# Will this change to a Trainium2 kernel pass its check?

The kernel runs 3 model parts in a row (gemma1b, dsv2, olmo1) on the 8 cores of one Trainium2 chip. It is written with Tile and Bass and kept as a source tree under src/, which a build step joins into one file. The check builds it, runs it in the instruction-level simulator with the race detector on, and compares the outputs with a reference. The source before the change passes.

## The change

~~~diff
--- a/src/common/lanes.py
+++ b/src/common/lanes.py
@@ -9,7 +9,8 @@
     def done(self, inst):
         inst.then_inc(self.sem, 1)
         self.count += 1
-        return Mark(self.sem, self.count)
+        self.last = Mark(self.sem, self.count)
+        return self.last
     def wait(self, *marks):
         want = {}
         for m in flat(marks):
--- a/src/common/stream.py
+++ b/src/common/stream.py
@@ -1,4 +1,6 @@
 from src.common.lanes import Mark
+def tiles(dram, k0, k1, p=128):
+    return dram[p * k0 : p * k1, :].rearrange("(k p) c -> p k c", p=p)
 class Stream:
     def __init__(self, k, depth=16):
         self.k, self.depth, self.count = k, depth, 0
--- a/src/dsv2/fold.py
+++ b/src/dsv2/fold.py
@@ -13,7 +13,7 @@
         sb.put("fold", [128, 384], F32, "D", LAST - 1536)
     dest, raw, n = sb[f"d_{what}"], sb[f"d_{what}_raw"], {"wkv": 192, "wq": 384}[what]
     temp = sb["fold"][:, 0:n]
-    dve.wait(k.m[f"d_{what}_raw"], k.m["gains1"], k.m.get("folded"))
+    dve.wait(k.m.get(f"d_{what}_raw"), k.m.get(("loaded", f"d_{what}_raw")), k.m["gains1"], k.m.get("folded"))
     if j < 7:
         a = ts(dve, temp, raw[:, j + 9, :], g[:, j + 9 : j + 10], ALU.mult)
         dve.wait(a)
@@ -24,7 +24,7 @@
             a = ts(dve, out, src, g[:, j : j + 1], ALU.mult)
     k.m["folded"] = k.m[f"d_{what}"] = a
 def fold_lift(k):
-    k.dve.wait(k.m["d_lift_raw"], k.m["gains1"])
+    k.dve.wait(k.m["loaded", "d_lift"], k.m["gains1"])
     for j in range(4):
         k.m["d_lift"] = ts(k.dve, k.sb["d_lift"][:, j, :], k.sb["d_lift"][:, j, :], k.g["d_c"][:, j : j + 1], ALU.mult)
 def turn_tables(k, bank):
--- a/src/dsv2/inputs.py
+++ b/src/dsv2/inputs.py
@@ -1,32 +1,31 @@
 import concourse.bass as bass
 from src.common.consts import Batch
 from src.common.kit import BF
+from src.common.stream import tiles
 from src.dsv2.config import FF, HIDDEN, PAD
 def load_small(k):
     batch = Batch(k, k.pool, "dsv2_small")
     for name in ("cos", "sin"):
         batch.load(k.sb.tiny(f"d_{name}", [128, 2, 32], BF)[:], k.ins[f"dsv2_{name}"].rearrange("(i p) c -> p i c", p=128))
     k.m["dsv2_small"] = batch.mark()
-def _tiles(k, name):
-    return k.ins[f"dsv2_{name}"].rearrange("(k p) c -> p k c", p=128)
 def load_kv(k, after=()):
-    kv, raw = _tiles(k, "w_kv"), k.sb["d_wkv_raw"]
+    kv, raw = tiles(k.ins["dsv2_w_kv"], 0, 16), k.sb["d_wkv_raw"]
     k.m["d_wkv_raw"] = [k.stream.load(raw[:, :, 0:128], kv[:, :, bass.ds((k.sp_pid // 2) * 128, 128)], after),
                         k.stream.load(raw[:, :, 128:192], kv[:, :, 512:576])]
-def load_queries(k, after=()):
-    k.m["d_wq_raw"] = k.stream.load(k.sb["d_wq_raw"][:], _tiles(k, "w_q"), after)
-    k.m["d_lift_raw"] = k.stream.load(k.sb["d_lift"][:], _tiles(k, "w_lift"))
-def load_wo(k, after=()):
-    k.m["d_wo"] = k.stream.load(k.sb["d_wo"][:], _tiles(k, "w_o"), after)
-def load_up(k, name, part, after):
-    out, tiles = k.sb[f"d_{name}"][:, 0 : 16 * FF].rearrange("p (k c) -> p k c", k=16), slice(8 * part, 8 * part + 8)
-    k.m.setdefault(f"d_{name}", []).append(k.stream.load(out[:, tiles, :], _tiles(k, f"w_{name}")[:, tiles, :], after))
+def load_tiles(k, name, k0, k1, after=()):
+    out = {"w_q": "d_wq_raw", "w_lift": "d_lift", "w_o": "d_wo"}[name]
+    k.m.setdefault(("loaded", out), []).append(k.stream.load(k.sb[out][:, k0:k1, :], tiles(k.ins[f"dsv2_{name}"], k0, k1), after))
+def load_up(k, name, k0, k1, after):
+    out = k.sb[f"d_{name}"][:, FF * k0 : FF * k1].rearrange("p (k c) -> p k c", c=FF)
+    k.m.setdefault(f"d_{name}", []).append(k.stream.load(out, tiles(k.ins[f"dsv2_w_{name}"], k0, k1), after))
 def pad(k, after):
     k.pool.wait(after)
     for name in ("d_gate", "d_up"):
         k.m["d_pad"] = k.pool.done(k.nc.gpsimd.memset(k.sb[name][:, 16 * FF : 16 * FF + PAD], 0.0))
-def load_down(k, after):
-    down, n = k.ins["dsv2_w_down"], HIDDEN[-1][1]
-    k.m["d_down"] = [k.stream.load(k.sb["d_down"][:, 0:5, :], down[0:640, :].rearrange("(k p) c -> p k c", p=128), after),
-                     k.stream.load(k.sb["d_down"][0:n, 5, :], down[640:684, :])]
+def load_down(k, k0, k1, after):
+    down, n, full = k.ins["dsv2_w_down"], HIDDEN[-1][1], min(k1, 5)
+    if k0 < full:
+        k.m.setdefault("d_down", []).append(k.stream.load(k.sb["d_down"][:, k0:full, :], tiles(down, k0, full), after))
+    if k1 == 6:
+        k.m.setdefault("d_down", []).append(k.stream.load(k.sb["d_down"][0:n, 5, :], down[640:684, :], after))
 
--- a/src/dsv2/mlp.py
+++ b/src/dsv2/mlp.py
@@ -25,6 +25,24 @@
     a = k.banks.free[bank] = tt(k.dve, sb["d_b"][0:size, slot, 0:n], k.banks.acc(bank, size, n), sb["r2"][0:size, c0 : c0 + n], ALU.mult)
     k.dve.wait(a, k.m["d_a free", slot])
     k.m["d_s free", slot] = k.m["d_hid", g, j] = tt(k.dve, sb["d_hid"][0:size, j, c0 : c0 + n], sb["d_s"][0:size, slot, 0:n], sb["d_b"][0:size, slot, 0:n], ALU.mult)
+def down_first(k, i, half, bank, on_act):
+    sb, (c0, n) = k.sb, GROUPS[0]
+    y = k.banks.acc(bank, 128, 4 * n).rearrange("p (s t) -> p s t", s=4)
+    k.pe.wait(k.m["d_down"], k.banks.free[bank])
+    for s in range(4):
+        m = 2 * (4 * half + s) + i
+        for j, (_, size) in enumerate(HIDDEN):
+            k.pe.wait(k.m["d_hid", 0, j])
+            t = mm(k, y[:, s, :], sb["d_down"][0:size, j, 128 * m : 128 * m + 128], sb["d_hid"][0:size, j, c0 : c0 + n], j == 0, j == 5,
+                   mark=j == 5)
+    lane, src = k.act if on_act else k.dve, sb["d_y_src0"]
+    lane.wait(t)
+    out = src[:, 4 * half : 4 * half + 4, i, :]
+    k.banks.free[bank] = act_copy(k, out, y) if on_act else copy(k.dve, out, y)
+    k.m["d_y part", half] = k.banks.free[bank]
+    if half:
+        k.m["d_y", 0, i] = k.exchange.scatter(sb["d_y_dst0"][:, :, i, :], src[:, :, i, :], "R p S t -> S p R t",
+                                              after=[k.m["d_y part", 0], k.m["d_y part", 1]])
 def down_tile(k, g, i, s, bank, on_act):
     sb, (c0, n) = k.sb, GROUPS[g]
     src, dst, m = sb[f"d_y_src{g}"], sb[f"d_y_dst{g}"], 2 * s + i
--- a/src/dsv2/out.py
+++ b/src/dsv2/out.py
@@ -5,7 +5,7 @@
 from src.dsv2.config import YT
 def w_o(k, banks, h):
     sb = k.sb
-    k.pe.wait(k.m["d_mix", h], k.m["d_wo"])
+    k.pe.wait(k.m["d_mix", h], k.m["loaded", "d_wo"])
     for m in (0, 1):
         k.pe.wait(k.banks.free[banks[m]] if h == 0 else None)
         for r in range(8):
--- a/src/gemma1b/inputs.py
+++ b/src/gemma1b/inputs.py
@@ -1,6 +1,7 @@
 import numpy as np
 import concourse.bass as bass
 from src.common.consts import NEVER, Batch, inline
+from src.common.stream import tiles
 from src.gemma1b.config import FF, HIDDEN, KT, PAD, WINDOW
 def masks():
     out = []
@@ -8,38 +9,36 @@
         gap = np.arange(p, 384, 2)[:, None] - np.arange(384)[None, :]
         out.append(np.where((gap >= 0) & (gap < WINDOW), 0.0, NEVER))
     return np.stack(out, axis=1)
-def _tiles(k, name):
-    return k.ins[f"gemma1b_{name}"].rearrange("(k p) c -> p k c", p=128)
 def load_x(k):
     x, cols = k.ins["gemma1b_x"].rearrange("(i p) d -> p i d", p=128), [slice(384 * i, 384 * i + 384) for i in range(3)]
     k.m["x"] = [k.stream.load(k.sb["x_tok"][:, :, c], x[:, :, c]) for c in cols]
+    k.m["cos"] = [k.stream.load(k.sb[name][:], k.ins[f"gemma1b_{name}"].rearrange("(i p) d -> p i d", p=128)) for name in ("cos", "sin")]
 def load_qkv(k):
     for name, cols in (("w_k", slice(0, 256)), ("w_q", slice(512, 768)), ("w_v", slice(256, 512))):
-        k.m[name] = k.stream.load(k.sb["w_qkv"][:, :, cols], _tiles(k, name))
+        k.m[name] = k.stream.load(k.sb["w_qkv"][:, :, cols], tiles(k.ins[f"gemma1b_{name}"], 0, KT))
 def load_out(k):
     rows, x48 = k.ins["gemma1b_x"], k.sb["x48"]
     k.m["x48"] = [k.stream.load(x48[0:32, :], rows[bass.ds(k.sp_pid * 32, 32), :]), k.stream.load(x48[32:48, :], rows[bass.ds(k.sp_pid * 16 + 256, 16), :])]
-    k.m["w_o"] = k.stream.load(k.sb["w_o"][:], _tiles(k, "w_o"))
-def hidden(k, name):
-    return k.sb[name][:, 0 : KT * FF].rearrange("p (k c) -> p k c", k=KT)
-def load_mlp(k, name, after=()):
-    if name != "w_down":
-        k.m[name] = k.stream.load(hidden(k, name), _tiles(k, name), after)
-        return
+    k.m["w_o"] = k.stream.load(k.sb["w_o"][:], tiles(k.ins["gemma1b_w_o"], 0, 8))
+def load_up(k, name, k0, k1, after=()):
+    out = k.sb[name][:, FF * k0 : FF * k1].rearrange("p (k c) -> p k c", c=FF)
+    k.m.setdefault(name, []).append(k.stream.load(out, tiles(k.ins[f"gemma1b_{name}"], k0, k1), after))
+def load_down(k, k0, k1, after=()):
     down, n = k.ins["gemma1b_w_down"], HIDDEN[-1][1]
-    k.m["w_down"] = [k.stream.load(k.sb["w_down"][:, 0:6, :], down[0:768, :].rearrange("(k p) c -> p k c", p=128), after),
-                     k.stream.load(k.sb["w_down"][0:n, 6, :], down[768:864, :])]
+    full = min(k1, 6)
+    if k0 < full:
+        k.m.setdefault("w_down", []).append(k.stream.load(k.sb["w_down"][:, k0:full, :], tiles(down, k0, full), after))
+    if k1 == 7:
+        k.m.setdefault("w_down", []).append(k.stream.load(k.sb["w_down"][0:n, 6, :], down[768:864, :], after))
 def pad(k):
     for name in ("w_gate", "w_up"):
         k.m["pad"] = k.pool.done(k.nc.gpsimd.memset(k.sb[name][:, KT * FF : KT * FF + PAD], 0.0))
 def load_small(k):
     sb = k.sb
-    a, c = Batch(k, k.act, "gemma_cos"), Batch(k, k.act, "gemma_own")
-    for name in ("cos", "sin"):
-        a.load(sb[name][:], k.ins[f"gemma1b_{name}"].rearrange("(i p) d -> p i d", p=128))
+    a, c = Batch(k, k.act, "gemma_gains"), Batch(k, k.act, "gemma_own")
     for i, name in enumerate(("g_kn", "g_qn")):
         a.load(sb["head_gains"][0:1, 256 * i : 256 * i + 256], k.ins[f"gemma1b_{name}"].rearrange("(a c) -> a c", a=1))
-    k.m["cos"] = a.mark()
+    k.m["g_n"] = a.mark()
     own, mask = bass.ds(k.act_pid % 2, 1), inline(k, "gemma_mask", masks())
     for name in ("cos", "sin"):
         src, t = k.ins[f"gemma1b_{name}"].rearrange("(i two) d -> i two d", two=2), sb[f"{name}_q"]
--- a/src/gemma1b/mlp.py
+++ b/src/gemma1b/mlp.py
@@ -31,6 +31,7 @@
     lane.wait(t)
     e = k.banks.free[bank] = act_copy(k, out, y) if on_act else copy(k.dve, out, y)
     k.m.setdefault(("y parts", g), []).append(e)
+    k.m[f"y{g} parts"] = k.pe.last
     if m % 3 == 2:
         part = slice(m - 2, m + 1)
         k.m["y", g, m // 3] = k.exchange.scatter(dst[:, :, part, :], src[:, :, part, :], "R p S k t -> S p R k t", after=k.m["y parts", g])
--- a/src/gemma1b/tables.py
+++ b/src/gemma1b/tables.py
@@ -1,7 +1,7 @@
 from src.common.kit import ALU
 from src.common.ops import mm, tt
 def spread_gains(k, bank):
-    k.pe.wait(k.m["cos"], k.m["ones"], k.banks.free[bank])
+    k.pe.wait(k.m["g_n"], k.m["ones"], k.banks.free[bank])
     k.m["head gains"] = mm(k, k.banks.acc(bank, 128, 512), k.sb["ones"][0:1, :], k.sb["head_gains"][0:1, :], True, True, mark=True)
 def build(k, what, bank, part=None):
     sb, dve = k.sb, k.dve
--- a/src/olmo1/attend.py
+++ b/src/olmo1/attend.py
@@ -47,7 +47,7 @@
     k.m["o_new v"] = k.banks.free[new_bank] = tt(k.dve, sb["o_qxk"][:], sb["o_vT"][:], w, ALU.mult)
 def mix(k, first, last, bank):
     sb, out = k.sb, k.banks.acc(bank, 128, PAIRS)
-    k.pe.wait(k.m["o_pT"], k.m["o_v", 0], k.m["o_v", 1], k.m["o_v", 2], k.banks.free[bank] if first == 0 else None)
+    k.pe.wait(k.m["o_pT"], k.m["o_v"], k.banks.free[bank] if first == 0 else None)
     for pair in range(first, last):
         v = sb["o_v0"][:, pair, :] if pair < 64 else sb["o_v1"][:, pair - 64, :]
         t = mm(k, out[:, pair : pair + 1], v, sb["o_pT"][:, pair : pair + 1], True, True, mark=pair == last - 1)
--- a/src/olmo1/inputs.py
+++ b/src/olmo1/inputs.py
@@ -1,13 +1,15 @@
+from src.common.stream import tiles
 from src.olmo1.config import CHUNK
 def load_keys(k, chunk, after):
     h, b = divmod(CHUNK * chunk, 48)
     k.m["keys", chunk] = k.stream.load(k.sb["o_keys"][:, chunk % 2], k.ins["olmo1_k_past"][b : b + CHUNK, h, :, :].rearrange("b s e -> s b e"), after)
-def load_projection(k, i, after):
-    name = "qkv"[i]
-    k.m["o_w raw", i] = k.stream.load(k.sb["o_w"][:, :, 256 * i : 256 * i + 256], k.ins[f"olmo1_w_{name}"].rearrange("(k p) c -> p k c", p=128), after)
+def load_projection(k, i, k0, k1, after):
+    out, name = k.sb["o_w"][:, k0:k1, 256 * i : 256 * i + 256], "qkv"[i]
+    k.m.setdefault(("o_w", i), []).append(k.stream.load(out, tiles(k.ins[f"olmo1_w_{name}"], k0, k1), after))
 def load_values(k, part, after):
-    h, b0, b1, out = ((0, 0, 48, k.sb["o_v0"][:, 0:48, :]), (1, 0, 16, k.sb["o_v0"][:, 48:64, :]), (1, 16, 48, k.sb["o_v1"][:]))[part]
-    k.m["o_v", part] = k.stream.load(out, k.ins["olmo1_v_past"][b0:b1, h, :, :].rearrange("b s e -> s b e"), after)
+    h, b = divmod(CHUNK * part, 48)
+    out = k.sb["o_v0"][:, CHUNK * part : CHUNK * part + CHUNK, :] if part < 4 else k.sb["o_v1"][:, CHUNK * (part - 4) : CHUNK * (part - 3), :]
+    k.m.setdefault("o_v", []).append(k.stream.load(out, k.ins["olmo1_v_past"][b : b + CHUNK, h, :, :].rearrange("b s e -> s b e"), after))
 def load_wo(k, after):
-    k.m["o_wo"] = k.stream.load(k.sb["o_wo"][:], k.ins["olmo1_w_o"].rearrange("(k p) c -> p k c", p=128), after)
+    k.m["o_wo"] = k.stream.load(k.sb["o_wo"][:], tiles(k.ins["olmo1_w_o"], 0, 16), after)
 
--- a/src/olmo1/plan.py
+++ b/src/olmo1/plan.py
@@ -5,7 +5,8 @@
     at = row("C", 0, ("o_v0", [128, 64, 128], BF), ("y1T", [128, 8, 2, 48], BF), ("o_c", [128, 16, 48], BF), ("o_sq", [128, 16, 48], BF),
              ("o_mix", [128, 8, 2, 48], BF))
     assert at <= 22656
-    row("C", 22656, ("o_keys", [128, 2, 16, 128], BF))
+    row("C", 0, ("o_keys", [128, 2, 16, 128], BF))
+    row("D", 30208, ("o_cg", [128, 16, 48], BF))
     at = row("D", 32768, ("o_v1", [128, 32, 128], BF), ("o_qk", [128, 4, 48], BF), ("o_vT", [128, 96], F32), ("o_q", [128, 96], BF),
              ("o_qxk", [128, 96], F32), ("o_s", [128, 96], F32))
     assert at <= 43712
--- a/src/olmo1/project.py
+++ b/src/olmo1/project.py
@@ -1,5 +1,5 @@
 from src.common.kit import ALU, BF, F32
-from src.common.norms import column_sums, over_tiles, squares
+from src.common.norms import column_sums, over_tiles, over_tokens, squares
 from src.common.ops import copy, mm, rsqrt, stt, ts, tt
 def prepare(k):
     sb, dve = k.sb, k.dve
@@ -9,11 +9,6 @@
     dve.wait(a)
     k.m["o_rot"] = stt(dve, sb.tiny("o_rot", [128, 128], BF)[:], k.c["swap128"], k.g["sin"], temp[:], ALU.mult, ALU.add)
     k.m["ones_f"] = k.pool.done(k.nc.gpsimd.memset(sb.tiny("ones_f", [128, 1], F32)[:], 1.0))
-def fold(k, i):
-    k.dve.wait(k.m["o_w raw", i], k.m["gains1"])
-    for j in range(16):
-        w = k.sb["o_w"][:, j, 256 * i : 256 * i + 256]
-        k.m["o_w", i] = ts(k.dve, w, w, k.g["o_a"][:, j : j + 1], ALU.mult)
 def send(k):
     k.m["y1T"] = k.exchange.gather(k.sb["y1T"][:], k.sb["y1b"][:, :, 0:48], "R p m t -> S p R m t", after=[k.m["y1b", 0, 0], k.m["y1b", 0, 1]])
 def center(k, bank):
@@ -21,13 +16,15 @@
     mean, t = column_sums(k, bank, [y[:, j, :] for j in range(16)], sb["over2048"][:], [k.m["y1T"], k.m["over2048"]])
     k.dve.wait(k.m["y1T"], t)
     k.m["o_c"] = k.banks.free[bank] = tt(k.dve, sb["o_c"][:], y, over_tiles(mean, 16), ALU.subtract)
+    k.dve.wait(k.m["o_c"])
+    k.m["o_cg"] = tt(k.dve, sb["o_cg"][:], sb["o_c"][:], over_tokens(k.g["o_a"], 48), ALU.mult)
     k.m["o_sq"] = squares(k, sb["o_c"][:], k.m["o_c"], sb["o_sq"][:])
 def project(k, i, bank):
     out = k.banks.acc(bank, 128, 288).rearrange("p (t b) -> p t b", t=6)
-    k.pe.wait(k.m["o_c"], k.m["o_w", i], k.banks.free[bank] if i == 0 else None)
+    k.pe.wait(k.m["o_cg"], k.m["o_w", i], k.banks.free[bank] if i == 0 else None)
     for part in (2 * i, 2 * i + 1):
         for j in range(16):
-            k.m["o_qkv"] = mm(k, out[:, part, :], k.sb["o_w"][:, j, 128 * part : 128 * part + 128], k.sb["o_c"][:, j, :], j == 0, j == 15, mark=j == 15)
+            k.m["o_qkv"] = mm(k, out[:, part, :], k.sb["o_w"][:, j, 128 * part : 128 * part + 128], k.sb["o_cg"][:, j, :], j == 0, j == 15, mark=j == 15)
 def token_scales(k, bank):
     sb = k.sb
     scale = sb.tiny("o_scale", [128, 48], F32)
--- a/src/schedule.py
+++ b/src/schedule.py
@@ -19,8 +19,8 @@
     act_tables.use(k, "exp")
     inputs.load_qkv(k)
     inputs.load_out(k)
-    inputs.load_mlp(k, "w_gate")
-    inputs.load_mlp(k, "w_up")
+    for k0 in (0, 3, 6):
+        inputs.load_up(k, "w_gate", k0, k0 + 3)
     inputs.pad(k)
     consts.load_second(k)
     d_inputs.load_small(k)
@@ -28,35 +28,37 @@
     consts.turn_gains(k, 0, 7)
     turn_x.turn_tile(k, 0)
     turn_x.turn_tile(k, 1)
-    tables.spread_gains(k, 7)
     for kt in range(2, 9):
         turn_x.turn_tile(k, kt)
         qkv.keys(k, kt - 2)
-        if kt in (3, 5, 7, 8):
-            tables.build(k, "k", 7, (3, 5, 7, 8).index(kt))
-        if kt in (4, 6, 8):
-            turn_x.token_squares(k, (4, 6, 8).index(kt))
+        if kt in (3, 5):
+            turn_x.token_squares(k, (3, 5).index(kt))
+    turn_x.token_squares(k, 2)
     qkv.keys(k, 7)
     qkv.keys(k, 8)
     turn_x.token_scales(k)
     qkv.project(k, "q", 0)
+    tables.spread_gains(k, 1)
+    tables.build(k, "k", 1)
     qkv.rotate(k, "k", 0, 0)
     qkv.project(k, "q", 1)
     qkv.rotate(k, "k", 1, 1)
     qkv.turn_rotated(k, "k", 0, 0)
-    tables.build(k, "q", 7)
+    tables.build(k, "q", 1)
     qkv.project(k, "v", 0)
     qkv.rotate(k, "k", 2, 0)
     qkv.turn_rotated(k, "k", 1, 1)
     qkv.rotate(k, "q", 0, 1)
     qkv.values(k, 0)
     qkv.project(k, "v", 1)
+    inputs.load_up(k, "w_up", 0, 3, k.pe.last)
     qkv.turn_rotated(k, "k", 2, 0)
     qkv.rotate(k, "q", 1, 0)
     qkv.turn_rotated(k, "q", 0, 1)
     attend.scores(k, 0, 2)
     qkv.values(k, 1)
     qkv.project(k, "v", 2)
+    inputs.load_up(k, "w_up", 3, 6, k.pe.last)
     qkv.turn_rotated(k, "q", 1, 0)
     attend.scores(k, 1, 3)
     qkv.values(k, 2)
@@ -65,56 +67,62 @@
     attend.turn_probs(k, 1, 5)
     attend.mix(k, 7)
 def gemma1b_out(k):
-    inputs.load_mlp(k, "w_down", k.m["mix"].ready)
-    d_inputs.load_kv(k, [k.m["kr", "q", 1], k.m["xo"]])
     consts.turn_gains(k, 1, 6)
     fold.turn_tables(k, 7)
+    inputs.load_up(k, "w_up", 6, 9, k.m["mix"])
+    inputs.load_down(k, 0, 3)
     out.w_o(k, 0)
     out.residual(k, 0, 1, 0)
-    d_inputs.load_queries(k, k.m["hT", 0].ready)
     out.residual(k, 1, 6, 0)
     act_tables.use(k, "gelu")
 def gemma1b_mlp(k):
     done = [k.m["x1", 1], k.m["y_attn"]]
-    d_inputs.load_wo(k)
-    for name in ("gate", "up"):
-        for part in (0, 1):
-            d_inputs.load_up(k, name, part, done)
+    paced = (
+        lambda after: (inputs.load_down(k, 3, 7, after),),
+        lambda after: (d_inputs.load_kv(k, [after, k.m["kr", "q", 1], k.m["xo"]]),),
+        lambda after: (d_inputs.load_tiles(k, "w_q", 0, 8, after),),
+        lambda after: (d_inputs.load_tiles(k, "w_q", 8, 16, after),),
+        lambda after: (d_inputs.load_tiles(k, "w_lift", 0, 4, after),),
+        lambda after: (d_inputs.load_tiles(k, "w_o", 0, 16, after),),
+        lambda after: (d_inputs.load_up(k, "gate", 0, 4, [after, *done]),),
+    )
     d_inputs.pad(k, done)
     for j in range(7):
+        paced[j](k.pe.last if j else k.m["hT", 0])
         mlp.up_tile(k, 0, j, ((2, 3)[j % 2], (4, 5)[j % 2]))
-        for i in {1: (0, 1), 2: (2, 3), 3: (4, 5), 4: (6, 7), 5: (8,)}.get(j, ()):
+        for i in {3: (0, 1, 2), 4: (3, 4, 5), 5: (6, 7, 8)}.get(j, ()):
             fold.fold_tile(k, "wkv", i)
-    fold.fold_tile(k, "wq", 0)
     for m in range(9):
         mlp.down_tile(k, 0, m, (6, 7, 0, 1)[m % 4], m % 2 == 1)
-        if m < 8:
-            fold.fold_tile(k, "wq", m + 1)
+        fold.fold_tile(k, "wq", m)
+        if m in (0, 3):
+            d_inputs.load_up(k, "gate", 4 + 4 * (m == 3), 8 + 4 * (m == 3), k.pe.last)
     fold.fold_lift(k)
     for j in range(3):
         mlp.up_tile(k, 1, j, ((2, 3)[j % 2], (4, 5)[j % 2]))
     act_tables.use(k, "exp")
+    d_inputs.load_up(k, "gate", 12, 16, k.m["y", 0, 2])
     finish.finish(k, 0, 1, 6)
     finish.hand_over(k, 7)
     act_tables.use(k, "gelu")
     for j in range(3, 7):
         mlp.up_tile(k, 1, j, ((2, 3)[j % 2], (4, 5)[j % 2]))
     act_tables.use(k, "exp")
-def turn_keys(k, *halves):
+def turn_keys(k, banks, *halves):
     for n in halves:
-        o_keys.turn_half(k, n // 2, n % 2, (4, 5)[n % 2], n % 2 == 1)
+        o_keys.turn_half(k, n // 2, n % 2, banks[n % 2], n % 2 == 1)
         if n % 2 and n // 2 < 4:
             o_inputs.load_keys(k, n // 2 + 2, k.m["keys read", n // 2])
 def dsv2_attention(k):
     k.m["kT free"] = [k.m["hid", 1, 6]]
-    for chunk in (0, 1):
-        o_inputs.load_keys(k, chunk, [k.m["folded"]])
     project.latents(k, 0)
     for part, bank in ((2, 1), (0, 2), (1, 3)):
         project.query_tile(k, part, bank)
     project.rotate_queries(k, 4)
     for m in range(9):
         mlp.down_tile(k, 1, m, (5, 6, 7)[m % 3], m % 2 == 1)
+    for k0 in (0, 4, 8, 12):
+        d_inputs.load_up(k, "up", k0, k0 + 4, k.m["kvT"])
     lift.latent_squares(k)
     lift.keys(k, 0, 0)
     lift.keys(k, 1, 1)
@@ -126,75 +134,81 @@
     lift.scale_keys(k, 1, 1)
     d_attend.scores(k, 0, 6)
     d_attend.scores(k, 1, 7)
-    turn_keys(k, 0, 1)
+    finish.finish(k, 1, 4, 5)
     for h in (0, 1):
         d_attend.turn_probs(k, h, h)
         d_attend.mix(k, h, 2 + h)
-    turn_keys(k, 2, 3)
-    finish.finish(k, 1, 0, 1)
     finish.rows(k, 0, (6, 7))
     finish.rows(k, 1, (0, 1))
+    d_inputs.load_down(k, 0, 2, [k.m["folded"], k.m["d_mix", 1]])
     d_out.w_o(k, (2, 3), 0)
     d_out.w_o(k, (2, 3), 1)
     d_out.residual(k, 0, 2)
     d_out.residual(k, 1, 3)
     d_out.send_sums(k, 6)
-    turn_keys(k, 4, 5, 6, 7)
     o_project.prepare(k)
 def dsv2_mlp_first(k):
+    d_inputs.load_down(k, 2, 4, k.m["xg", 1])
+    d_inputs.load_down(k, 4, 6, ())
+    o_w_free = [k.m["y", 1, 2].read, k.m["y0_rows", 1].read, k.m["y1 parts"]]
+    for k0 in (0, 8):
+        o_inputs.load_projection(k, 0, k0, k0 + 8, o_w_free)
     d_out.token_scales(k, 5)
     act_tables.use(k, "silu")
     for j in range(6):
         d_mlp.gate(k, 0, j, j % 2)
         d_mlp.up(k, 0, j, 2 + j % 2)
-        if j < 4:
-            turn_keys(k, 8 + j)
-    d_inputs.load_down(k, k.m["keys read", 5])
-    for i in (0, 1):
-        for s in range(8):
-            d_mlp.down_tile(k, 0, i, s, 4 + s % 4, s % 2 == 1)
+    for i in (0, 1):
+        for half in (0, 1):
+            d_mlp.down_first(k, i, half, 4 + 2 * i + half, half == 1)
 def dsv2_rest_and_olmo1(k):
     gate = lambda j: d_mlp.gate(k, 1, j, j % 2)
     up = lambda j: d_mlp.up(k, 1, j, 2 + j % 2)
-    after = [k.m["y", 1, 2].read, k.m["y0_rows", 1].read]
-    for i in range(3):
-        o_inputs.load_projection(k, i, after)
-    o_inputs.load_values(k, 0, ())
-    o_inputs.load_values(k, 1, ())
-    o_inputs.load_values(k, 2, ())
-    o_inputs.load_wo(k, ())
+    act_tables.use(k, "silu")
     gate(0), up(0)
     for i in (0, 1):
         d_mlp.finish(k, 0, i, 7)
     o_project.send(k)
+    act_tables.use(k, "exp")
+    for i in (1, 2):
+        for k0 in (0, 8):
+            o_inputs.load_projection(k, i, k0, k0 + 8, k.m["y1T"])
+    for c in (0, 1):
+        o_inputs.load_keys(k, c, k.m["d_y", 0, 1])
     gate(1), up(1)
-    act_tables.use(k, "exp")
     o_project.center(k, 4)
-    for i in range(3):
-        o_project.fold(k, i)
     gate(2)
     for i in range(3):
         o_project.project(k, i, 5)
     o_project.token_scales(k, 4)
+    turn_keys(k, (6, 7), 0, 1, 2, 3)
     up(2)
     o_project.rotate(k, 6, 5)
     gate(3)
+    turn_keys(k, (6, 7), 4, 5, 6, 7)
+    up(3)
+    turn_keys(k, (6, 7), 8, 9, 10, 11)
+    for part in (2, 3, 4, 5, 0, 1):
+        o_inputs.load_values(k, part, k.m["keys read", 5] if part == 0 else ())
+    o_inputs.load_wo(k, ())
+    gate(4)
     o_attend.scores(k, 0, 96, 4)
-    up(3)
+    up(4)
     o_attend.turn_scores(k, 4, 5, 6)
-    gate(4)
+    gate(5)
     o_attend.softmax(k, 5, 6)
-    up(4)
-    act_tables.use(k, "silu")
-    o_attend.turn_probs(k, 7, 6)
-    o_attend.mix(k, 0, 96, 4)
-    gate(5), up(5)
-    act_tables.use(k, "exp")
-    o_out.w_o(k, 4)
-    o_out.rows(k, 5)
+    up(5)
     for i in (0, 1):
         for s in range(8):
-            d_mlp.down_tile(k, 1, i, s, (0, 1, 2, 3, 6)[s % 5], s % 2 == 1)
+            d_mlp.down_tile(k, 1, i, s, (0, 1, 2, 3)[s % 4], s % 2 == 1)
+            if (i, s) == (0, 0):
+                o_attend.turn_probs(k, 7, 6)
+            if (i, s) == (0, 3):
+                o_attend.mix(k, 0, 96, 4)
+            if (i, s) == (1, 2):
+                o_out.w_o(k, 4)
+            if (i, s) == (1, 4):
+                o_out.rows(k, 5)
     for i in (0, 1):
         d_mlp.finish(k, 1, i, 7)
         rows.rows(k, i, i)
~~~

## Review

The change moves o_keys to row C offset 0, adds o_cg in row D, splits loads and reorders olmo1 work. Which tiles are placed in which row and at which offset over src/?

~~~text
$ grep -rnE 'row\(|\.put\(|LAST|free_all|def row' src
src/olmo1/plan.py:4:    row("B", 0, ("o_kT", [128, 96, 128], BF), ("o_w", [128, 16, 768], BF))
src/olmo1/plan.py:5:    at = row("C", 0, ("o_v0", [128, 64, 128], BF), ("y1T", [128, 8, 2, 48], BF), ("o_c", [128, 16, 48], BF), ("o_sq", [128, 16, 48], BF),
src/olmo1/plan.py:8:    row("C", 22656, ("o_keys", [128, 2, 16, 128], BF))
src/olmo1/plan.py:9:    at = row("D", 32768, ("o_v1", [128, 32, 128], BF), ("o_qk", [128, 4, 48], BF), ("o_vT", [128, 96], F32), ("o_q", [128, 96], BF),
src/olmo1/plan.py:12:    row("D", 62176 - 8192, ("o_wo", [128, 16, 256], BF))
src/olmo1/plan.py:13:    row("D", 31744, ("o_e", [96, 128], F32), ("o_p", [96, 128], BF), ("o_pT", [128, 96], BF))
src/olmo1/out.py:12:def rows(k, bank):
src/gemma1b/plan.py:5:    row("A", 0, ("x_tok", [128, 3, 1152], BF), ("xT", [128, 9, 384], BF), ("w_qkv", [128, 9, 768], BF), ("w_o", [128, 8, 1152], BF))
src/gemma1b/plan.py:6:    row("B", 0, ("w_gate", [128, KT * FF + PAD], BF), ("w_up", [128, KT * FF + PAD], BF), ("w_down", [128, 7, 1152], BF))
src/gemma1b/plan.py:7:    row("C", 22656, ("junk", [128, 3, 1152], BF), ("x48", [48, 1152], BF))
src/gemma1b/plan.py:8:    at = row("D", 0, ("mask", [128, 2, 384], BF), ("cos", [128, 3, 128], BF), ("sin", [128, 3, 128], BF),
src/gemma1b/plan.py:13:    at = row("D", at, ("mix_src", [128, 8, 2, 24], BF), ("mix", [128, 8, 2, 24], BF), ("cos_q", [128, 2, 128], BF),
src/gemma1b/plan.py:16:    at = row("D", 32768, ("xo", [128, 9, 48], BF), ("nsq", [128, 9, 48], BF), ("yg", [128, 9, 48], F32),
src/gemma1b/plan.py:20:    row("D", 29824, ("y0_tok1", [16, 1152], BF))
src/gemma1b/plan.py:21:    at = row("D", 0, ("hT0", [128, 8, 9, 32], BF), ("hT1", [128, 8, 9, 16], BF), ("act1", [128, 2, 256], BF), ("hid", [128, 7, 384], BF))
src/gemma1b/plan.py:22:    at = row("D", at, ("y_src0", [128, 8, 9, 32], BF), ("y_dst0", [128, 8, 9, 32], BF), ("y_src1", [128, 8, 9, 16], BF),
src/gemma1b/finish.py:21:def rows(k, g, banks):
src/common/arena.py:24:        return self.put(name, shape, dtype, "CONST", at)
src/common/arena.py:25:    def row(self, zone, at, *items):
src/common/arena.py:30:            self.put(name, shape, dtype, zone, at)
src/common/ops.py:27:def rowmax(k, out, a):
src/common/softmax.py:3:def row_softmax(k, name, parts, ready, scale):
src/dsv2/rows.py:2:def rows(k, m, bank):
src/dsv2/plan.py:5:    row("C", 0, ("d_wq", [128, 9, 384], BF), ("d_wkv", [128, 9, 192], BF), ("d_lift", [128, 4, 512], BF), ("d_wo", [128, 16, 256], BF),
src/dsv2/plan.py:7:    row("C", 27264, ("d_wq_raw", [128, 16, 384], BF), ("d_wkv_raw", [128, 16, 192], BF))
src/dsv2/plan.py:8:    row("A", 0, ("d_gate", [128, 16 * FF + PAD], BF), ("d_up", [128, 16 * FF + PAD], BF))
src/dsv2/plan.py:9:    row("D", 43712, ("yT", [128, 8, 9, 32], BF), ("r", [128, 8, 32], F32), ("kvT", [128, 8, 2, 128], BF), ("kv_src", [128, 2, 128], BF),
src/dsv2/plan.py:13:    row("D", 0, ("lat_sq", [128, 4, 256], BF), ("lat_r", [128, 256], F32), ("d_v", [128, 2, 256], BF), ("d_prob", [128, 2, 384], F32),
src/dsv2/plan.py:15:    row("D", 13312, ("d_mix", [128, 8, 2, 256], BF))
src/dsv2/plan.py:16:    row("D", 25600, ("xg_src", [128, 2, 256], BF))
src/dsv2/plan.py:17:    row("D", 27136, ("x2", [128, 2, 256], F32))
src/dsv2/plan.py:18:    row("D", 0, ("xg", [128, 8, 2, 256], BF), ("r2", [128, 256], F32), ("d_a", [128, 2, 256], F32), ("d_s", [128, 2, 256], BF),
src/dsv2/plan.py:20:    row("D", 43712, ("d_y_dst0", [128, 8, 2, 48], BF), ("d_y_dst1", [128, 8, 2, 208], BF), ("y1b", [128, 2, 256], BF),
src/dsv2/fold.py:3:LAST = 62176
src/dsv2/fold.py:13:        sb.put("fold", [128, 384], F32, "D", LAST - 1536)
src/dsv2/fold.py:31:    wide = k.sb.put("d_wide", [128, 2, 2, 4, 32], BF, "D", LAST - 1024)
~~~

How does dsv2/plan.py place its tiles in full?

~~~text
$ cat -n src/dsv2/plan.py | sed -n '1,30p'
1	from src.common.kit import BF, F32
2	from src.dsv2.config import FF, PAD
3	def place(k):
4	    row = k.sb.row
5	    row("C", 0, ("d_wq", [128, 9, 384], BF), ("d_wkv", [128, 9, 192], BF), ("d_lift", [128, 4, 512], BF), ("d_wo", [128, 16, 256], BF),
6	        ("d_down", [128, 6, 2048], BF))
7	    row("C", 27264, ("d_wq_raw", [128, 16, 384], BF), ("d_wkv_raw", [128, 16, 192], BF))
8	    row("A", 0, ("d_gate", [128, 16 * FF + PAD], BF), ("d_up", [128, 16 * FF + PAD], BF))
9	    row("D", 43712, ("yT", [128, 8, 9, 32], BF), ("r", [128, 8, 32], F32), ("kvT", [128, 8, 2, 128], BF), ("kv_src", [128, 2, 128], BF),
10	        ("qn", [128, 2, 256], BF), ("q_raw", [128, 256], BF), ("q_rot", [128, 256], BF), ("d_t1", [128, 256], F32),
11	        ("d_t2", [128, 256], F32), ("d_cosT", [128, 256], BF), ("d_sinT", [128, 256], BF), ("d_mix_src", [128, 2, 256], BF),
12	        ("k_rot", [128, 256], BF), ("kn", [128, 2, 256], BF))
13	    row("D", 0, ("lat_sq", [128, 4, 256], BF), ("lat_r", [128, 256], F32), ("d_v", [128, 2, 256], BF), ("d_prob", [128, 2, 384], F32),
14	        ("d_probn", [128, 2, 384], BF), ("d_probT", [128, 2, 384], BF), ("x2_sq", [128, 2, 256], BF))
15	    row("D", 13312, ("d_mix", [128, 8, 2, 256], BF))
16	    row("D", 25600, ("xg_src", [128, 2, 256], BF))
17	    row("D", 27136, ("x2", [128, 2, 256], F32))
18	    row("D", 0, ("xg", [128, 8, 2, 256], BF), ("r2", [128, 256], F32), ("d_a", [128, 2, 256], F32), ("d_s", [128, 2, 256], BF),
19	        ("d_b", [128, 2, 256], BF), ("d_hid", [128, 6, 256], BF), ("d_y_src0", [128, 8, 2, 48], BF), ("d_y_src1", [128, 8, 2, 208], BF))
20	    row("D", 43712, ("d_y_dst0", [128, 8, 2, 48], BF), ("d_y_dst1", [128, 8, 2, 208], BF), ("y1b", [128, 2, 256], BF),
21	        ("y1_tok", [128, 2, 256], BF))
~~~

How does src/common/stream.py count loads, semaphores and their limit of depth?

~~~text
$ cat -n src/common/stream.py | sed -n '1,40p'
1	from src.common.lanes import Mark
2	class Stream:
3	    def __init__(self, k, depth=16):
4	        self.k, self.depth, self.count = k, depth, 0
5	        self.ring = [k.tc.alloc_semaphore(f"stream{i}") for i in range(depth)]
6	    def load(self, out, in_, after=()):
7	        sp = self.k.sp
8	        sp.wait(after)
9	        turn, slot = divmod(self.count, self.depth)
10	        self.count += 1
11	        if turn:
12	            sp.wait(Mark(self.ring[slot], 16 * turn))
13	        sp.eng.dma_start(out=out, in_=in_).then_inc(self.ring[slot], 16)
14	        return Mark(self.ring[slot], 16 * (turn + 1))
~~~

o_cg at row D 30208 lies in the bytes of y0_tok1 at 29824 on the 16 partitions of y0_tok1. Further hazards: o_keys over d_wq, late PSUM banks, SP waits, split loads. How does src/gemma1b/finish.py write and read y0_tok1, and which waits do its rows set?

~~~text
$ cat -n src/gemma1b/finish.py | sed -n '1,60p'
1	from src.common.kit import ALU, F32
2	from src.common.norms import squares, token_scale
3	from src.common.ops import act_copy, tt, turn
4	from src.gemma1b.config import GROUPS, KT
5	from src.gemma1b.mlp import total
6	from src.gemma1b.out import after_norm, own
7	def finish(k, g, bank, sum_bank):
8	    sb, t = k.sb, own(g)
9	    y, ready = total(k, g, bank)
10	    k.banks.free[bank], a = after_norm(k, g, y, ready, k.g["g_m2"], sum_bank)
11	    k.dve.wait(a)
12	    k.m["y0b", g] = tt(k.dve, sb[f"y0b{g}"][:], sb["yg"][:, :, t], sb["x1"][:, :, t], ALU.add)
13	def hand_over(k, bank):
14	    sb = k.sb
15	    y, sq = sb["y0b0"][:], sb["nsq"][:, :, own(0)]
16	    k.m["yT"] = k.exchange.gather(sb["yT"][:], y, "R p k t -> S p R k t", after=[k.m["y0b", 0]])
17	    a = squares(k, y, k.m["y0b", 0], sq)
18	    ones = [sb["twos"][:] if kt < 7 else sb["ones"][:] for kt in range(KT)]
19	    a = token_scale(k, sq, [a, k.m["twos"]], sb.tiny("r_src", [128, 32], F32)[:], 2048, bank, ones)
20	    k.m["r"] = k.exchange.gather(sb["r"][:], sb["r_src"][:], "R p t -> S p R t", after=[a])
21	def rows(k, g, banks):
22	    sb, n = k.sb, GROUPS[g][1]
23	    k.pe.wait(k.m["y0b", g])
24	    done = []
25	    for b, k0, k1 in ((banks[0], 0, 5), (banks[1], 5, 9)):
26	        k.pe.wait(k.banks.free[b])
27	        for kt in range(k0, k1):
28	            t = turn(k, k.banks.turn(b, n, 128, 128 * (kt - k0)), sb[f"y0b{g}"][:, kt, :], k.c["ident"], mark=kt == k1 - 1)
29	        k.act.wait(t)
30	        e = k.banks.free[b] = act_copy(k, sb[f"y0_tok{g}"][:, 128 * k0 : 128 * k1], k.banks.turn(b, n, 128 * (k1 - k0)))
31	        done.append(e)
32	    k.m["y0_rows", g] = k.exchange.gather(k.out_rows[g][:, :, :], sb[f"y0_tok{g}"][:], "R p f -> S R p f", after=done)
~~~

Where are exchange marks, ready and read used, and which class defines gather and scatter?

~~~text
$ grep -rnE '\.ready|\.read\b|exchange|class |def (scatter|gather|mark)' src
src/olmo1/project.py:18:    k.m["y1T"] = k.exchange.gather(k.sb["y1T"][:], k.sb["y1b"][:, :, 0:48], "R p m t -> S p R m t", after=[k.m["y1b", 0, 0], k.m["y1b", 0, 1]])
src/olmo1/attend.py:57:        k.m["o_mix"] = k.exchange.gather(sb["o_mix"][:].rearrange("p r h b -> p r (h b)"), sb["o_q"][:], "R p f -> S p R f", after=[a])
src/olmo1/out.py:19:    k.m["y2_rows"] = k.exchange.gather(k.out_rows[3][:, :, :], tok[:], "R p c -> S R p c", after=[a])
src/gemma1b/mlp.py:36:        k.m["y", g, m // 3] = k.exchange.scatter(dst[:, :, part, :], src[:, :, part, :], "R p S k t -> S p R k t", after=k.m["y parts", g])
src/gemma1b/finish.py:16:    k.m["yT"] = k.exchange.gather(sb["yT"][:], y, "R p k t -> S p R k t", after=[k.m["y0b", 0]])
src/gemma1b/finish.py:20:    k.m["r"] = k.exchange.gather(sb["r"][:], sb["r_src"][:], "R p t -> S p R t", after=[a])
src/gemma1b/finish.py:32:    k.m["y0_rows", g] = k.exchange.gather(k.out_rows[g][:, :, :], sb[f"y0_tok{g}"][:], "R p f -> S R p f", after=done)
src/gemma1b/attend.py:34:    k.m["mix"] = k.exchange.scatter(sb["mix"][:].rearrange("p r h t -> p r (h t)"), sb["mix_src"][:].rearrange("p s h t -> p s (h t)"),
src/gemma1b/out.py:38:    k.m["hT", g] = k.exchange.gather(sb[f"hT{g}"][:], sb[f"h_src{g}"][:], "R p k t -> S p R k t", after=[a])
src/schedule.py:68:    inputs.load_mlp(k, "w_down", k.m["mix"].ready)
src/schedule.py:74:    d_inputs.load_queries(k, k.m["hT", 0].ready)
src/schedule.py:159:    after = [k.m["y", 1, 2].read, k.m["y0_rows", 1].read]
src/schedule.py:208:    k.pool.wait(k.exchange.all_read)
src/schedule.py:211:    k.pool.wait(k.m["y1_rows", 0], k.m["y1_rows", 1], k.m["y2_rows"], k.exchange.all_read)
src/common/finished.py:1:class Finished:
src/common/finished.py:5:    def mark_all(self):
src/common/kit.py:4:from src.common.exchange import Exchange
src/common/kit.py:13:class Kit:
src/common/kit.py:25:        self.exchange = Exchange(self)
src/common/arena.py:5:class Arena:
src/common/banks.py:2:class Banks:
src/common/stream.py:2:class Stream:
src/common/lanes.py:1:class Mark:
src/common/lanes.py:4:class Lane:
src/common/consts.py:25:class Batch:
src/common/consts.py:31:    def mark(self):
src/common/exchange.py:2:class Exchange:
src/common/exchange.py:12:        mark.read = Mark(read, pool.eng.remote_dma_broadcast_local_sem_inc)
src/common/exchange.py:13:        mark.ready = after
src/common/exchange.py:14:        self.all_read.append(mark.read)
src/common/exchange.py:16:    def gather(self, out, in_, word, after=()):
src/common/exchange.py:18:    def scatter(self, out, in_, word, after=()):
src/dsv2/mlp.py:42:        k.m["d_y", g, i] = k.exchange.scatter(dst[:, :, i, :], src[:, :, i, :], "R p S t -> S p R t", after=k.m["d_y parts", g])
src/dsv2/project.py:19:    k.m["kvT"] = k.exchange.gather(sb["kvT"][:], sb["kv_src"][:], "R p f t -> S p R f t", after=[e])
src/dsv2/rows.py:10:    k.m["y1_rows", m] = k.exchange.gather(k.out_rows[2][:, m, :, :, :], src, "R p i c -> S R p i c", after=[e])
src/dsv2/attend.py:28:    k.m["d_mix", h] = k.exchange.gather(sb["d_mix"][:, :, h, :], sb["d_mix_src"][:, h, :], "R p t -> S p R t", after=[e])
src/dsv2/out.py:22:    k.m["xg", m] = k.exchange.gather(sb["xg"][:, :, m, :], sb["xg_src"][:, m, :], "R p t -> S p R t", after=[g])
src/dsv2/out.py:34:    k.m["part"] = k.exchange.gather(sb["part"][:], src[:], "R p c -> S p R c", after=[a])
src/build.py:43:class Module:
src/build.py:112:            self.edit(n.lineno, line.index(n.name.encode(), line.index(b"class " if isinstance(n, ast.ClassDef) else b"def ", n.col_offset) + 4), n.name, self.prefix + n.name)
~~~

On which lane does the exchange issue, and what do its marks hold?

~~~text
$ cat -n src/common/exchange.py | sed -n '1,25p'
1	from src.common.lanes import Mark
2	class Exchange:
3	    def __init__(self, k):
4	        self.k, self.all_read = k, []
5	    def _send(self, after, out, in_, **word):
6	        pool = self.k.pool
7	        pool.wait(after)
8	        n = len(self.all_read)
9	        arrived, read = self.k.tc.alloc_semaphore(f"arrived{n}"), self.k.tc.alloc_semaphore(f"read{n}")
10	        trigger = pool.eng.remote_dma_broadcast_einops(out, in_, remote_sem=arrived, local_sem=read, **word)
11	        mark = Mark(arrived, trigger.ins.remote_sem_inc())
12	        mark.read = Mark(read, pool.eng.remote_dma_broadcast_local_sem_inc)
13	        mark.ready = after
14	        self.all_read.append(mark.read)
15	        return mark
16	    def gather(self, out, in_, word, after=()):
17	        return self._send(after, out, in_, repeat=word)
18	    def scatter(self, out, in_, word, after=()):
19	        return self._send(after, out, in_, rearrange=word)
~~~

The exchanges issue on pool. How does src/olmo1/project.py write o_c and use the gathered y1T?

~~~text
$ cat -n src/olmo1/project.py | sed -n '1,49p'
1	from src.common.kit import ALU, BF, F32
2	from src.common.norms import column_sums, over_tiles, squares
3	from src.common.ops import copy, mm, rsqrt, stt, ts, tt
4	def prepare(k):
5	    sb, dve = k.sb, k.dve
6	    temp = sb.tiny("o_rot_t", [128, 128], F32)
7	    dve.wait(k.m["consts"], k.m["gains1"])
8	    a = ts(dve, temp[:], k.c["ident"], k.g["cos"], ALU.mult)
9	    dve.wait(a)
10	    k.m["o_rot"] = stt(dve, sb.tiny("o_rot", [128, 128], BF)[:], k.c["swap128"], k.g["sin"], temp[:], ALU.mult, ALU.add)
11	    k.m["ones_f"] = k.pool.done(k.nc.gpsimd.memset(sb.tiny("ones_f", [128, 1], F32)[:], 1.0))
12	def fold(k, i):
13	    k.dve.wait(k.m["o_w raw", i], k.m["gains1"])
14	    for j in range(16):
15	        w = k.sb["o_w"][:, j, 256 * i : 256 * i + 256]
16	        k.m["o_w", i] = ts(k.dve, w, w, k.g["o_a"][:, j : j + 1], ALU.mult)
17	def send(k):
18	    k.m["y1T"] = k.exchange.gather(k.sb["y1T"][:], k.sb["y1b"][:, :, 0:48], "R p m t -> S p R m t", after=[k.m["y1b", 0, 0], k.m["y1b", 0, 1]])
19	def center(k, bank):
20	    sb, y = k.sb, k.sb["y1T"][:].rearrange("p r m t -> p (r m) t")
21	    mean, t = column_sums(k, bank, [y[:, j, :] for j in range(16)], sb["over2048"][:], [k.m["y1T"], k.m["over2048"]])
22	    k.dve.wait(k.m["y1T"], t)
23	    k.m["o_c"] = k.banks.free[bank] = tt(k.dve, sb["o_c"][:], y, over_tiles(mean, 16), ALU.subtract)
24	    k.m["o_sq"] = squares(k, sb["o_c"][:], k.m["o_c"], sb["o_sq"][:])
25	def project(k, i, bank):
26	    out = k.banks.acc(bank, 128, 288).rearrange("p (t b) -> p t b", t=6)
27	    k.pe.wait(k.m["o_c"], k.m["o_w", i], k.banks.free[bank] if i == 0 else None)
28	    for part in (2 * i, 2 * i + 1):
29	        for j in range(16):
30	            k.m["o_qkv"] = mm(k, out[:, part, :], k.sb["o_w"][:, j, 128 * part : 128 * part + 128], k.sb["o_c"][:, j, :], j == 0, j == 15, mark=j == 15)
31	def token_scales(k, bank):
32	    sb = k.sb
33	    scale = sb.tiny("o_scale", [128, 48], F32)
34	    var, t = column_sums(k, bank, [sb["o_sq"][:, j, :] for j in range(16)], sb["over2048"][:], [k.m["o_sq"]])
35	    k.act.wait(t)
36	    k.m["o_scale"] = k.banks.free[bank] = rsqrt(k, scale[:], scale[:], var, 1.0, sb["eps"][:])
37	def rotate(k, bank, qkv_bank):
38	    sb, dve = k.sb, k.dve
39	    qkv = k.banks.acc(qkv_bank, 128, 288).rearrange("p (t b) -> p t b", t=6)
40	    dve.wait(k.m["o_qkv"], k.m["o_scale"])
41	    a = tt(dve, sb["o_qk"][:], qkv[:, 0:4, :], over_tiles(sb["o_scale"][:], 4), ALU.mult)
42	    k.m["o_vT"] = k.banks.free[qkv_bank] = tt(dve, sb["o_vT"][:].rearrange("p (h b) -> p h b", h=2), qkv[:, 4:6, :], over_tiles(sb["o_scale"][:], 2), ALU.mult)
43	    k.pe.wait(a, k.m["o_rot"], k.banks.free[bank])
44	    rot = k.banks.acc(bank, 128, 192)
45	    t = mm(k, rot, sb["o_rot"][:], sb["o_qk"][:].rearrange("p a b -> p (a b)"), True, True, mark=True)
46	    dve.wait(t)
47	    k.m["o_q"] = copy(dve, sb["o_q"][:], rot[:, 0:96])
48	    dve.wait(k.m["o_q"])
49	    k.m["o_qxk"] = k.banks.free[bank] = tt(dve, sb["o_qxk"][:], sb["o_q"][:], rot[:, 96:192], ALU.mult)
~~~

Which banks, marks and copies does turn_half use when it reads o_keys?

~~~text
$ cat -n src/olmo1/keys.py | sed -n '1,14p'
1	from src.common.ops import act_copy, copy, turn
2	from src.olmo1.config import CHUNK
3	def turn_half(k, chunk, part, bank, on_act):
4	    sb = k.sb
5	    k.pe.wait(k.m["keys", chunk], k.banks.free[bank])
6	    for i in range(8):
7	        t = turn(k, k.banks.turn(bank, 128, 128, 128 * i), sb["o_keys"][:, chunk % 2, 8 * part + i, :], k.c["ident"], mark=i == 7)
8	    k.m["keys read", chunk] = t
9	    pair = CHUNK * chunk + 8 * part
10	    out, src = sb["o_kT"][:, pair : pair + 8, :].rearrange("p a s -> p (a s)"), k.banks.turn(bank, 128, 1024)
11	    lane = k.act if on_act else k.dve
12	    lane.wait(t, k.m["kT free"])
13	    e = k.banks.free[bank] = act_copy(k, out, src) if on_act else copy(k.dve, out, src)
14	    k.m.setdefault("o_kT", []).append(e)
~~~

What does src/schedule.py do from dsv2_rest_and_olmo1 to its end, and which waits close the kernel?

~~~text
$ cat -n src/schedule.py | sed -n '156,212p'
156	def dsv2_rest_and_olmo1(k):
157	    gate = lambda j: d_mlp.gate(k, 1, j, j % 2)
158	    up = lambda j: d_mlp.up(k, 1, j, 2 + j % 2)
159	    after = [k.m["y", 1, 2].read, k.m["y0_rows", 1].read]
160	    for i in range(3):
161	        o_inputs.load_projection(k, i, after)
162	    o_inputs.load_values(k, 0, ())
163	    o_inputs.load_values(k, 1, ())
164	    o_inputs.load_values(k, 2, ())
165	    o_inputs.load_wo(k, ())
166	    gate(0), up(0)
167	    for i in (0, 1):
168	        d_mlp.finish(k, 0, i, 7)
169	    o_project.send(k)
170	    gate(1), up(1)
171	    act_tables.use(k, "exp")
172	    o_project.center(k, 4)
173	    for i in range(3):
174	        o_project.fold(k, i)
175	    gate(2)
176	    for i in range(3):
177	        o_project.project(k, i, 5)
178	    o_project.token_scales(k, 4)
179	    up(2)
180	    o_project.rotate(k, 6, 5)
181	    gate(3)
182	    o_attend.scores(k, 0, 96, 4)
183	    up(3)
184	    o_attend.turn_scores(k, 4, 5, 6)
185	    gate(4)
186	    o_attend.softmax(k, 5, 6)
187	    up(4)
188	    act_tables.use(k, "silu")
189	    o_attend.turn_probs(k, 7, 6)
190	    o_attend.mix(k, 0, 96, 4)
191	    gate(5), up(5)
192	    act_tables.use(k, "exp")
193	    o_out.w_o(k, 4)
194	    o_out.rows(k, 5)
195	    for i in (0, 1):
196	        for s in range(8):
197	            d_mlp.down_tile(k, 1, i, s, (0, 1, 2, 3, 6)[s % 5], s % 2 == 1)
198	    for i in (0, 1):
199	        d_mlp.finish(k, 1, i, 7)
200	        rows.rows(k, i, i)
201	def first(k):
202	    gemma1b_attention(k)
203	    gemma1b_out(k)
204	    gemma1b_mlp(k)
205	    dsv2_attention(k)
206	    k.pool.wait(k.m["y0_rows", 0], k.m["y0_rows", 1])
207	def second(k):
208	    k.pool.wait(k.exchange.all_read)
209	    dsv2_mlp_first(k)
210	    dsv2_rest_and_olmo1(k)
211	    k.pool.wait(k.m["y1_rows", 0], k.m["y1_rows", 1], k.m["y2_rows"], k.exchange.all_read)
212	    k.finished.mark_all()
~~~

second() at line 208 makes pool wait for all reads, so y1T follows the y0_tok1 read on each core. Which bank waits and matmul marks does src/gemma1b/mlp.py set?

~~~text
$ cat -n src/gemma1b/mlp.py | sed -n '1,44p'
1	from src.common.kit import ACT, ALU
2	from src.common.ops import act_copy, activate, copy, mm, tt
3	from src.gemma1b.config import FF, GROUPS, HIDDEN, KT
4	def up_tile(k, g, j, banks):
5	    sb, pe = k.sb, k.pe
6	    first, n = GROUPS[g]
7	    (h0, size), cols, c0, slot = HIDDEN[j], 8 * n, 8 * first, j % 2
8	    for w, bank in zip(("w_gate", "w_up"), banks):
9	        pe.wait(k.m["hT", g], k.m[w], k.m["pad"], k.banks.free[bank])
10	        for kt in range(KT):
11	            t = mm(k, k.banks.acc(bank, 128, cols), sb[w][:, FF * kt + h0 : FF * kt + h0 + 128], sb[f"hT{g}"][:, :, kt, :],
12	                   kt == 0, kt == KT - 1, mark=kt == KT - 1)
13	        if w == "w_gate":
14	            k.act.wait(t, k.m.get(("act1 free", slot)))
15	            a = k.banks.free[bank] = activate(k, sb["act1"][0:size, slot, 0:cols], k.banks.acc(bank, size, cols), ACT.Gelu_apprx_tanh)
16	    k.dve.wait(a, t)
17	    e = tt(k.dve, sb["hid"][0:size, j, c0 : c0 + cols], sb["act1"][0:size, slot, 0:cols], k.banks.acc(banks[1], size, cols), ALU.mult)
18	    k.banks.free[banks[1]] = k.m["act1 free", slot] = k.m["hid", g, j] = e
19	def down_tile(k, g, m, bank, on_act):
20	    sb, pe = k.sb, k.pe
21	    first, n = GROUPS[g]
22	    cols, c0 = 8 * n, 8 * first
23	    src, dst = sb[f"y_src{g}"], sb[f"y_dst{g}"]
24	    pe.wait(k.m["w_down"], k.banks.free[bank])
25	    for j, (_, size) in enumerate(HIDDEN):
26	        pe.wait(k.m["hid", g, j])
27	        t = mm(k, k.banks.acc(bank, 128, cols), sb["w_down"][0:size, j, 128 * m : 128 * m + 128], sb["hid"][0:size, j, c0 : c0 + cols],
28	               j == 0, j == 6, mark=j == 6)
29	    out, y = src[:, :, m, :], k.banks.acc(bank, 128, cols).rearrange("p (s t) -> p s t", s=8)
30	    lane = k.act if on_act else k.dve
31	    lane.wait(t)
32	    e = k.banks.free[bank] = act_copy(k, out, y) if on_act else copy(k.dve, out, y)
33	    k.m.setdefault(("y parts", g), []).append(e)
34	    if m % 3 == 2:
35	        part = slice(m - 2, m + 1)
36	        k.m["y", g, m // 3] = k.exchange.scatter(dst[:, :, part, :], src[:, :, part, :], "R p S k t -> S p R k t", after=k.m["y parts", g])
37	def total(k, g, bank, chunks=(0, 1, 2)):
38	    n = GROUPS[g][1]
39	    y = k.banks.acc(bank, 128, 9 * n).rearrange("p (k t) -> p k t", k=KT)
40	    for c in chunks:
41	        k.pe.wait(k.m["y", g, c], k.banks.free[bank])
42	        for r in range(8):
43	            t = mm(k, y[:, 3 * c : 3 * c + 3, :], k.c["ident"], k.sb[f"y_dst{g}"][:, r, 3 * c : 3 * c + 3, :], r == 0, r == 7, mark=r == 7)
44	    return y, t
~~~

Which banks, lanes and marks do latents and query_tile of src/dsv2/project.py set?

~~~text
$ cat -n src/dsv2/project.py | sed -n '1,46p'
1	import concourse.bass as bass
2	from src.common.kit import ALU
3	from src.common.ops import mm, tt
4	from src.dsv2.config import YT
5	def latents(k, bank):
6	    sb, out = k.sb, k.banks.acc(bank, 128, 256)
7	    half = k.pe_parity
8	    k.pe.wait(k.m["yT"], k.m["d_wkv"], k.banks.free[bank])
9	    for part in (0, 1):
10	        for kt in range(YT):
11	            w = sb["d_wkv"][:, kt, 64 * part : 64 * part + 128]
12	            t = mm(k, out[:, 128 * part : 128 * part + 128], w, sb["yT"][:, bass.ds(half * 4, 4), kt, :], kt == 0, kt == YT - 1, mark=kt == YT - 1)
13	    half = k.dve_pid % 2
14	    k.dve.wait(t, k.m["r"])
15	    for part in (0, 1):
16	        r, shape = sb["r"][:, bass.ds(half * 4, 4), :], lambda a: a.rearrange("p (a b) -> p a b", a=4)
17	        e = tt(k.dve, shape(sb["kv_src"][:, part, :]), shape(out[:, 128 * part : 128 * part + 128]), r, ALU.mult)
18	    k.banks.free[bank] = e
19	    k.m["kvT"] = k.exchange.gather(sb["kvT"][:], sb["kv_src"][:], "R p f t -> S p R f t", after=[e])
20	def query_tile(k, part, bank):
21	    sb = k.sb
22	    k.pe.wait(k.m["yT"], k.m["d_wq"], k.banks.free[bank])
23	    for kt in range(YT):
24	        t = mm(k, k.banks.acc(bank, 128, 256), sb["d_wq"][:, kt, 128 * part : 128 * part + 128], sb["yT"][:, :, kt, :],
25	               kt == 0, kt == YT - 1, mark=kt == YT - 1)
26	    k.dve.wait(t, k.m["r"])
27	    out = sb["q_raw"][:] if part == 2 else sb["qn"][:, part, :]
28	    k.m["query", part] = k.banks.free[bank] = tt(k.dve, out, k.banks.acc(bank, 128, 256), sb["r"][:].rearrange("p a b -> p (a b)"), ALU.mult)
29	def rotate(k, out, raw, ready, bank, swap, twice=None):
30	    sb, dve, acc = k.sb, k.dve, k.banks.acc(bank, 128, 512)
31	    k.pe.wait(ready, k.m["consts"], k.banks.free[bank])
32	    t = mm(k, acc[:, 0:256], swap, raw, True, True, mark=twice is None)
33	    if twice is not None:
34	        t = mm(k, acc[:, 256:512], twice, raw, True, True, mark=True)
35	        raw = acc[:, 256:512]
36	    dve.wait(t, k.m["d_tables"], k.m.get("d_t free"))
37	    tt(dve, sb["d_t1"][:], raw, sb["d_cosT"][:], ALU.mult)
38	    b = k.banks.free[bank] = tt(dve, sb["d_t2"][:], acc[:, 0:256], sb["d_sinT"][:], ALU.mult)
39	    dve.wait(b)
40	    k.m["d_t free"] = tt(dve, out, sb["d_t1"][:], sb["d_t2"][:], ALU.add)
41	    return k.m["d_t free"]
42	def rotate_queries(k, bank):
43	    k.m["q_rot"] = rotate(k, k.sb["q_rot"][:], k.sb["q_raw"][:], k.m["query", 2], bank, k.c["swap64"])
44	def rotate_keys(k, bank):
45	    rows = slice(64, 128)
46	    k.m["k_rot"] = rotate(k, k.sb["k_rot"][:], k.sb["kvT"][rows, 0:2, 1, :], k.m["kvT"], bank, k.c["swap_twice"][rows, :], k.c["twice"][rows, :])
~~~

Which mark does a matmul return in src/common/ops.py, and does it pass through Lane.done, where the change sets last?

~~~text
$ cat -n src/common/ops.py | sed -n '1,28p'
1	from src.common.kit import ACT, ALU, X
2	def mm(k, out, lhsT, rhs, start, stop, mark=False):
3	    inst = k.nc.tensor.matmul(out, lhsT=lhsT, rhs=rhs, start=start, stop=stop)
4	    return k.pe.done(inst) if mark else None
5	def turn(k, out, in_, ident, mark=False):
6	    inst = k.nc.tensor.transpose(out, in_, ident)
7	    return k.pe.done(inst) if mark else None
8	def activate(k, out, in_, func, scale=1.0, bias=None, accum=None):
9	    kw = {} if bias is None else {"bias": bias}
10	    return k.act.done(k.nc.scalar.activation(out, in_, func, scale=scale, accum_out=accum, **kw))
11	def act_copy(k, out, in_, scale=1.0):
12	    return activate(k, out, in_, ACT.Copy, scale=scale)
13	def tt(lane, out, a, b, op):
14	    return lane.done(lane.eng.tensor_tensor(out=out, in0=a, in1=b, op=op))
15	def ts(lane, out, a, s1, op0, s2=None, op1=None):
16	    if op1 is None:
17	        return lane.done(lane.eng.tensor_scalar(out=out, in0=a, scalar1=s1, scalar2=None, op0=op0))
18	    return lane.done(lane.eng.tensor_scalar(out=out, in0=a, scalar1=s1, scalar2=s2, op0=op0, op1=op1))
19	def stt(lane, out, a, s, b, op0, op1):
20	    return lane.done(lane.eng.scalar_tensor_tensor(out=out, in0=a, scalar=s, in1=b, op0=op0, op1=op1))
21	def rsqrt(k, out, log, a, scale, eps):
22	    t = activate(k, log, a, ACT.Ln, scale=scale, bias=eps)
23	    k.act.wait(t)
24	    return activate(k, out, log, ACT.Exp, scale=-0.5)
25	def copy(lane, out, a):
26	    return lane.done(lane.eng.tensor_copy(out=out, in_=a))
27	def rowmax(k, out, a):
28	    return k.dve.done(k.nc.vector.reduce_max(out=out, in_=a, axis=X))
~~~

A marked matmul or turn returns k.pe.done, which sets last. No line read makes a hazard fire. Does the check agree that the changed kernel passes?

## Verdict

1. The change splits and delays loads, moves o_keys to C 0 to 8192, adds o_cg at D 30208 to 31744, turns keys on banks 6 and 7, and applies gain o_a to o_c instead of o_w.
2. o_keys covers d_wq and part of d_wkv, read by PE in latents and query_tile. SP first waits for "y1 parts", a later PE mark. Part 0 of o_v0 waits for keys read 5 and part 1 follows on SP.
3. o_cg meets y0_tok1 (D 29824 to 32128) on the 16 partitions of y0_tok1. Pool waits for all_read at schedule.py line 208 before sending y1T, and DVE waits for y1T. This risk weighs most, and it is closed.
4. o_w (B 24576 up) covers w_down; "y1 parts" is the PE mark of the last gemma down tile.
5. d_down at C 22656 covers the raw weights; SP waits for folded and d_mix first.
6. Banks: turn_half and down_first wait on and set banks.free.
7. SP waits name marks of earlier work whose own loads stand ahead, so no cycle was found.
8. Column tile j of o_c meets weight tile j, so the moved gain keeps the product up to rounding.
9. Open: src/build.py, src/main.py, src/common/consts.py and src/dsv2/attend.py were not read; likely harmless.

Forecast: passes.

## The check

~~~text
tile_stack_gemma1b_dsv2_olmo1.py: 42 modules, 1476 lines
Relative error of output 0 in the simulator: 4.914e-03
Relative error of output 1 in the simulator: 6.593e-03
Relative error of output 2 in the simulator: 7.537e-03
1 passed
~~~

## What the pass rests on

The check passed with relative errors 4.914e-03, 6.593e-03 and 7.537e-03, which agrees with the answer. o_v0 parts 0 and 1 share C 0 to 8192 with both o_keys slots. Does the kernel fail when SP loads part 0 without waiting for keys read 5?

The wait for keys read 5 orders the loads of o_v0 parts 0 and 1 (C 0 to 8192) after the PE turns of key chunks 4 and 5, which read the two slots of o_keys in the same bytes. Without it SP has last waited for keys read 3, before the load of chunk 5, so nothing orders the value loads with the turns of chunks 4 and 5. The race detector should report these accesses.

~~~diff
--- a/src/schedule.py
+++ b/src/schedule.py
@@ -189,7 +189,7 @@
     up(3)
     turn_keys(k, (6, 7), 8, 9, 10, 11)
     for part in (2, 3, 4, 5, 0, 1):
-        o_inputs.load_values(k, part, k.m["keys read", 5] if part == 0 else ())
+        o_inputs.load_values(k, part, ())
     o_inputs.load_wo(k, ())
     gate(4)
     o_attend.scores(k, 0, 96, 4)
~~~

Data race: the race detector likely raises RaceCondition between the DMA write of o_v0 part 0 or 1 and the PE reads of o_keys, or the load of chunk 5. The build itself should succeed.

~~~text
tile_stack_gemma1b_dsv2_olmo1.py: 42 modules, 1476 lines
E   concourse.bass_interp.WorkerRaceCondition: Worker process crashed during simulation: 1 (exit code 1), 2 (exit code 1), 3 (exit code 1), 4 (exit code 1), 5 (exit code 1), 6 (exit code 1), 7 (exit code 1), 8 (exit code 1)
E   Worker 1 raised bass_rust.RaceCondition: Single-core race (core 0)
E   WRITE(timed_kernel/o_v0_190) without proper synchronization with prior op READ(timed_kernel/o_keys_195) which is PE instruction #1498, but this WRITE is only synchronized with PE instructions through #1479. The current op is SDMA packets on HWDGE queue of SP (qSPDynamicHW) engines 0,1,2,3,4,5,6,7,8,9,10,11,12,13,14,15 (#55 on engine 0).
E   Prior Instruction I-2866 :  PE Matmult out=[dt.bfloat16@bank6_set+256:[[1024, 128], [1, 128]]] in=[dt.bfloat16@timed_kernel/tables_217_set:[[768, 128], [1, 128]], dt.bfloat16@timed_kernel/o_keys_195_set+256:[[4096, 128], [1, 128]]] start_tensor_calc=True stop_tensor_calc=True is_transpose=True tile_size=(128, 128) tile_position=(0, 0)  layer=timed_kernel
E   Current Instruction I-2917 :  SP DMACopy wait:S[stream6]>=48 out=[dt.bfloat16@timed_kernel/o_v0_190_set:[[8192, 128], [128, 16], [1, 128]]] in=[dt.bfloat16@olmo1_v_past_set:[[128, 128], [32768, 16], [1, 128]]] queue=qSPDynamicHW mode=Copy oob_is_err=True cce_op=AluOpType.bypass single_packet=False ant_dge_precooked=True  update:S[stream6]+=16 layer=timed_kernel
E   Prior READ AP: PhysicalAccessPattern(ap=[[4096, 128], [1, 128]], offset=256, dtype=dt.bfloat16, dynamic_ap_info=None, memref='timed_kernel/o_keys_195', memsetref='timed_kernel/o_keys_195_set', shape_register=None, bass_ap=None)
E   Current WRITE AP: PhysicalAccessPattern(ap=[[8192, 128], [128, 16], [1, 128]], offset=0, dtype=dt.bfloat16, dynamic_ap_info=None, memref='timed_kernel/o_v0_190', memsetref='timed_kernel/o_v0_190_set', shape_register=None, bass_ap=None)
E   Shadow view of prior READ:789
E   Shadow view of current WRITE:1892
E   Prior Instruction Traceback:
E     File "test_sim_stack_gemma1b_dsv2_olmo1.py", line 1161, in test_tile_stack_gemma1b_dsv2_olmo1
E       _rtest()
E     File "test_sim_stack_gemma1b_dsv2_olmo1.py", line 867, in test_tile_stack_gemma1b_dsv2_olmo1
E       _ret = tile_stack_gemma1b_dsv2_olmo1_kernel(tc, ins, outs)
E     File "src/main.py:31, in tile_stack_gemma1b_dsv2_olmo1_kernel
E       schedule__second(k)
E     File "src/schedule.py:224, in schedule__second
E       schedule__dsv2_rest_and_olmo1(k)
E     File "src/schedule.py:190, in schedule__dsv2_rest_and_olmo1
E       schedule__turn_keys(k, (6, 7), 8, 9, 10, 11)
E     File "src/schedule.py:113, in schedule__turn_keys
E       olmo1_keys__turn_half(k, n // 2, n % 2, banks[n % 2], n % 2 == 1)
E     File "src/olmo1/keys.py:7, in olmo1_keys__turn_half
E       t = common_ops__turn(k, k.banks.turn(bank, 128, 128, 128 * i), sb["o_keys"][:, chunk % 2, 8 * part + i, :], k.c["ident"], mark=i == 7)
E     File "src/common/ops.py:6, in common_ops__turn
E       inst = k.nc.tensor.transpose(out, in_, ident)
E   Current Instruction Traceback:
E     File "test_sim_stack_gemma1b_dsv2_olmo1.py", line 1161, in test_tile_stack_gemma1b_dsv2_olmo1
E       _rtest()
E     File "test_sim_stack_gemma1b_dsv2_olmo1.py", line 867, in test_tile_stack_gemma1b_dsv2_olmo1
E       _ret = tile_stack_gemma1b_dsv2_olmo1_kernel(tc, ins, outs)
E     File "src/main.py:31, in tile_stack_gemma1b_dsv2_olmo1_kernel
E       schedule__second(k)
E     File "src/schedule.py:224, in schedule__second
E       schedule__dsv2_rest_and_olmo1(k)
E     File "src/schedule.py:192, in schedule__dsv2_rest_and_olmo1
E       olmo1_inputs__load_values(k, part, ())
E     File "src/olmo1/inputs.py:12, in olmo1_inputs__load_values
E       k.m.setdefault("o_v", []).append(k.stream.load(out, k.ins["olmo1_v_past"][b : b + olmo1_config__CHUNK, h, :, :].rearrange("b s e -> s b e"), after))
E     File "src/common/stream.py:15, in load
E       sp.eng.dma_start(out=out, in_=in_).then_inc(self.ring[slot], 16)
E   caused by RuntimeError: in instruction I-2917: OpDebugInfo(OpDebugInfoData { op_name: None, tensorizer_id: None, filename: Some("tile_stack_gemma1b_dsv2_olmo1.py"), lineno: Some(128), bass_funcname: Some("common_stream__Stream.load"), kernel_name: Some("test_tile_stack_gemma1b_dsv2_olmo1:timed_kernel"), 
E   (The other workers' errors are in this exception's `raised`, and on stderr.)
1 failed
~~~

## Why

The changed kernel passes, with o_keys now at offset 0 of row C, in the same bytes as parts 0 and 1 of o_v0. In src/schedule.py the load of part 0 waits for k.m["keys read", 5], the mark of the last PE turn of chunk 5, and part 1 follows on SP. With that wait removed, the run raised RaceCondition: the SP queue's write of o_v0, ordered with PE only through instruction #1479, met the read of o_keys by PE instruction #1498. That isolates this wait. The orders behind o_cg, o_w, d_down and the PSUM banks were not isolated by a run.

In these runs, a load into the bytes of o_keys held when SP waited for the last key turn, as the d_down load did before the change, and raced when o_v0 was loaded without that wait.

Read before the verdict: src/dsv2/plan.py:1-30, src/common/stream.py:1-40, src/gemma1b/finish.py:1-60, src/common/exchange.py:1-25, src/olmo1/project.py:1-49, src/olmo1/keys.py:1-14, src/schedule.py:156-212, src/gemma1b/mlp.py:1-44, src/dsv2/project.py:1-46, src/common/ops.py:1-28.
